# Will this change to a Trainium2 kernel pass its check?

The kernel runs 3 model parts in a row (mamba780, stable3, mt5d) on the 8 cores of one Trainium2 chip. It is written with Tile and Bass and kept as a source tree under src/, which a build step joins into one file. The check builds it, runs it in the instruction-level simulator with the race detector on, and compares the outputs with a reference. The source before the change passes.

## The change

~~~diff
--- a/src/schedule.py
+++ b/src/schedule.py
@@ -32,9 +32,8 @@
         m_load.weights(g, m, ins, at, at.pid)
         s_load.cache(g, s.k, ins["stable3_k_past"], range(1))
         s_vectors = g.stream.vectors("s_vectors", nc.sync, s_load.vectors(s, ins))
-        s_load.cache(g, s.k, ins["stable3_k_past"], range(1, 6))
-        s_load.cache(g, s.k, ins["stable3_k_past"], range(6, 12), (0, 384, 640))
-        s_load.projections(g, s, ins, range(5))
+        s_load.cache(g, s.k, ins["stable3_k_past"], range(1, 12))
+        s_load.projections(g, s, ins)
         switch(g, LOG_EXP)
         at.ready = consts.build(g)
         at.cleared = links.clear(g, m)
@@ -69,7 +68,7 @@
     x.gather(m.y0[:], m.y[:], "R p c -> S p R c")
     nc.gpsimd.dma_start(out=by_core(outs[0][:, :]), in_=m.y0[:])
     with g.section("turn b"):
-        turns.turn("ADADADADADADAD")
+        turns.turn("ADADADADADA")
 def stable(g, m, s, t, at, x, ins, outs, turns):
     nc = g.nc
     with g.section("attention"):
@@ -98,7 +97,8 @@
         scores.rows(g, s, at, 0, scored[0])
         scores.scores(g, s, at, 1)
         scored.append(at.scored)
-        scores.scores(g, s, at, 2)
+        turns.turn("AAA")
+        scores.scores(g, s, at, 2, turns.free)
         softmax.powers(g, s, at, 0)
         scores.rows(g, s, at, 1, scored[1])
         softmax.weights(g, s, at, 0)
--- a/src/stable3/load.py
+++ b/src/stable3/load.py
@@ -8,22 +8,17 @@
         for s in range(2):
             loads.append((p.turn, p.turn[:, i, c.ROT * s:c.ROT * (s + 1)], get(name)[0:1, :].to_broadcast([c.B, c.ROT])))
     return loads
-def projections(g, p, ins, groups):
-    tickets = {}
-    for i in groups:
-        tile, tickets[i] = p.w[i], []
+def projections(g, p, ins):
+    for i, tile in enumerate(p.w):
         for j, name in enumerate(("w_q", "w_k", "w_v")):
             rows = ins["stable3_" + name].rearrange("(p k) c -> p k c", k=c.KT)[:, c.GROUP * i:c.GROUP * (i + 1), :]
-            tickets[i].append(g.stream.load(tile, tile[:, j], rows, run=256))
-    return tickets
-def cache(g, tiles, source, loads=range(2 * c.PAIRS // c.IN_TILE), cuts=(0, c.ROW)):
+            g.stream.load(tile, tile[:, j], rows, run=256)
+def cache(g, tiles, source, loads=range(2 * c.PAIRS // c.IN_TILE)):
     tickets = []
     for first in (c.IN_LOAD * i for i in loads):
         tile, at = tiles[first // c.IN_TILE][:].rearrange("p (m x) -> p m x", x=c.ROW), first % c.IN_TILE
         rows = source[2 * first:2 * (first + c.IN_LOAD)].rearrange("(m q) h (hi lo) e -> (q h hi) m (lo e)", q=2, lo=c.LOW)
-        for a, b in zip(cuts, cuts[1:]):
-            ticket = g.stream.load(tiles[first // c.IN_TILE], tile[:, at:at + c.IN_LOAD, a:b], rows[:, :, a:b])
-        tickets.append(ticket)
+        tickets.append(g.stream.load(tiles[first // c.IN_TILE], tile[:, at:at + c.IN_LOAD, :], rows))
     return tickets
 def head_weights(g, p, ins, pid):
     rows = ins["stable3_w_o"].rearrange("(k p) c -> p k c", p=c.HEAD)
--- a/src/stable3/project.py
+++ b/src/stable3/project.py
@@ -16,7 +16,7 @@
     nc, pe, act, dve = g.nc, g.pe, g.act, g.dve
     nc.scalar.wait_ge(pe.sem, at.qkv)
     at.k_raw = act.up(nc.scalar.copy(p.k_raw[:].rearrange("p h e -> p (h e)"), g.arena.bank(3)[:c.B, :c.OWN]))
-    act.up(nc.scalar.copy(p.v_new[:], g.arena.bank(4)[:c.B, :c.OWN]))
+    at.v_kept = act.up(nc.scalar.copy(p.v_new[:], g.arena.bank(4)[:c.B, :c.OWN]))
     nc.vector.wait_ge(pe.sem, at.qkv)
     at.turned = rotate(g, p, nc.vector, dve, g.arena.bank(2)[:c.B, :c.OWN].rearrange("p (h e) -> p h e", h=c.HEADS), p.q[:, :, c.PAD:c.PAD + c.HEAD], 0)
     g.finished(p.q, p.k_raw, p.v_new, p.turn, p.straight, p.swap, *g.arena.pairs[1:3])
--- a/src/stable3/scores.py
+++ b/src/stable3/scores.py
@@ -1,8 +1,8 @@
 from src.stable3 import config as c
-def scores(g, p, at, n):
+def scores(g, p, at, n, turned=()):
     nc, pe, dve = g.nc, g.pe, g.dve
     banks = g.arena.pairs[n % 2]
-    for ready in at.qb.values():
+    for ready in [*at.qb.values(), *turned]:
         nc.tensor.wait_ge(*ready)
     if n == 1:
         nc.tensor.wait_ge(g.act.sem, at.k_raw)
--- a/src/stable3/softmax.py
+++ b/src/stable3/softmax.py
@@ -4,12 +4,13 @@
 def new_scores(g, p, at):
     nc, pe, act, dve = g.nc, g.pe, g.act, g.dve
     at.mask = dve.up(nc.vector.tensor_scalar(p.mask[:], p.by_side[:].unsqueeze(1).unsqueeze(3).to_broadcast([128, c.LOW, 2, 16]), -c.HIDE, c.HIDE, Alu.mult, Alu.add))
-    ps = g.arena.bank(6)[:, :c.THIRDS]
+    ps = g.arena.bank(4)[:, :c.THIRDS]
+    nc.tensor.wait_ge(act.sem, at.v_kept)
     nc.tensor.wait_ge(dve.sem, at.s_spread)
     done = pe.up(nc.tensor.matmul(ps, p.s_spread[:].rearrange("p q a i l -> p (q a i l)"), p.third[:], start=True, stop=True))
     nc.scalar.wait_ge(pe.sem, done)
     at.new = act.up(nc.scalar.copy(p.new[:], ps))
-    g.finished(p.s_spread, p.third, p.new, p.by_side, p.mask, g.arena.pairs[3])
+    g.finished(p.s_spread, p.third, p.new, p.by_side, p.mask, g.arena.pairs[2])
 def powers(g, p, at, n):
     nc, act, dve = g.nc, g.act, g.dve
     one = slice(n, n + 1)
~~~

## Review

The change takes the column cuts off part of the stable3 key cache loads and the groups argument off projections, and it moves three turns and the PSUM bank of new_scores. What order of calls does src/schedule.py set around them?

~~~text
$ cat -n src/schedule.py | sed -n '1,80p'
1	from types import SimpleNamespace
2	from concourse import mybir
3	import concourse.bass as bass
4	from src.common import consts
5	from src.common.clock import warm
6	from src.common.tables import EXP_TANH, LOG_EXP, switch
7	from src.mamba780 import conv, decay, finish, gate, links, mix
8	from src.mamba780 import load as m_load
9	from src.mamba780 import norm as m_norm
10	from src.mt5d import add_out, cross_attention, forward, own_attention, prepare, source
11	from src.mt5d import load as t_load
12	from src.mt5d import norm as t_norm
13	from src.stable3 import config as sc
14	from src.stable3 import keys, masks, out, project, queries, scores, softmax, values
15	from src.stable3 import load as s_load
16	from src.stable3 import norm as s_norm
17	Engine = mybir.EngineType
18	ORDERED = {Engine.PE, Engine.Activation, Engine.DVE, Engine.Pool}
19	INT32 = mybir.dt.int32
20	def by_core(columns):
21	    return columns.rearrange("t (r c) -> t r c", r=8)
22	def mamba(g, m, s, t, at, x, ins, outs, turns):
23	    nc = g.nc
24	    with g.section("mamba in"):
25	        at.x = g.stream.vectors("m_x", nc.scalar, [(m.x, m.x[:], ins["mamba780_x"][:, :])])
26	        at.early = g.stream.vectors("m_early", nc.scalar, m_load.early(m, ins))
27	        at.rows = g.stream.vectors("rows", nc.scalar, g.vectors.loads)
28	        at.pid = nc.sync.partition_id()
29	        at.late = g.stream.vectors("m_late", nc.sync, m_load.late(m, ins, at.pid))
30	        at.w_pair = g.stream.vectors("m_pair", nc.sync, m_load.pair(m, ins))
31	        m_load.gate(g, m, ins, at)
32	        m_load.weights(g, m, ins, at, at.pid)
33	        s_load.cache(g, s.k, ins["stable3_k_past"], range(1))
34	        s_vectors = g.stream.vectors("s_vectors", nc.sync, s_load.vectors(s, ins))
35	        s_load.cache(g, s.k, ins["stable3_k_past"], range(1, 6))
36	        s_load.cache(g, s.k, ins["stable3_k_past"], range(6, 12), (0, 384, 640))
37	        s_load.projections(g, s, ins, range(5))
38	        switch(g, LOG_EXP)
39	        at.ready = consts.build(g)
40	        at.cleared = links.clear(g, m)
41	        queries.clear(g, s)
42	        masks.masks(g, s, at)
43	        s_norm.constants(g, s, s_vectors)
44	        conv.diagonals(g, m, at, range(3, 5), at.early, 7)
45	        m_norm.norm(g, m, at)
46	        decay.steps(g, m, at)
47	        warm(g, 5, 4)
48	        switch(g, EXP_TANH)
49	        conv.diagonals(g, m, at, range(0, 3), at.late, 6)
50	        at.pair = conv.conv(g, m, at, m.w_pair, at.w_pair, (3, 2), (4, 5))
51	        decay.fade(g, m, at)
52	        at.vectors = g.vectors.turn(g, at.rows, 7)
53	        gate.gate(g, m, at)
54	        links.links(g, m, at)
55	        conv.skips(g, m, at)
56	        at.val = conv.conv(g, m, at, m.w_val, at.w_val, (0, 3), (6, 7))
57	        warm(g, 5, 5)
58	        links.weighted(g, m, at)
59	        warm(g, 5, 3)
60	        mix.mix(g, m, at)
61	        warm(g, 5, 3)
62	        mix.parts(g, m, at)
63	        switch(g, LOG_EXP)
64	    x.deal(m.every[:].bitcast(INT32), m.mine[:].bitcast(INT32), "R p S c -> S p R c")
65	    with g.section("turn a"):
66	        turns.turn("ADADADADADADADAD")
67	    with g.section("mamba out"):
68	        finish.finish(g, m, at)
69	    x.gather(m.y0[:], m.y[:], "R p c -> S p R c")
70	    nc.gpsimd.dma_start(out=by_core(outs[0][:, :]), in_=m.y0[:])
71	    with g.section("turn b"):
72	        turns.turn("ADADADADADADAD")
73	def stable(g, m, s, t, at, x, ins, outs, turns):
74	    nc = g.nc
75	    with g.section("attention"):
76	        own = s_load.residual(g, s, m.y0, nc.gpsimd.partition_id())
77	        s_norm.stats(g, s, at, m.y0)
78	        warm(g, 2, 14, m.y0)
79	        s_norm.norm(g, s, at, m.y0)
80	        warm(g, 2, 6)
~~~

The lines show the cache loads of stable3_k_past on lines 33, 35 and 36, projections for range(5) on line 37, and 8 then 7 pairs of turns. What follows in stable?

~~~text
$ cat -n src/schedule.py | sed -n '80,155p'
80	        warm(g, 2, 6)
81	        project.project(g, s, at)
82	        v_loads = s_load.cache(g, s.v, ins["stable3_v_past"], range(8))
83	        nc.sync.wait_ge(*own)
84	        nc.sync.wait_ge(g.pe.sem, at.h_read)
85	        v_loads += s_load.cache(g, s.v, ins["stable3_v_past"], range(8, 12))
86	        s_load.head_weights(g, s, ins, at.pid)
87	        for names, tiles in ((("w_q", "w_k", "w_v"), (t.wq, t.wk, t.wv)), (("w_ck", "w_cv", "w_cq"), (t.wck, t.wcv, t.wcq))):
88	            t_load.heads(g, ins, at.pid, names, tiles)
89	        s_load.rest_weights(g, s, ins, at.pid)
90	        values.clear(g, s, at)
91	        project.turn(g, s, at)
92	        project.product(g, s, at)
93	        queries.queries(g, s, at)
94	        scores.scores(g, s, at, 0)
95	        scored = [at.scored]
96	        project.spread(g, s, at)
97	        softmax.new_scores(g, s, at)
98	        scores.rows(g, s, at, 0, scored[0])
99	        scores.scores(g, s, at, 1)
100	        scored.append(at.scored)
101	        scores.scores(g, s, at, 2)
102	        softmax.powers(g, s, at, 0)
103	        scores.rows(g, s, at, 1, scored[1])
104	        softmax.weights(g, s, at, 0)
105	        softmax.powers(g, s, at, 1)
106	        scores.rows(g, s, at, 2, at.scored)
107	        softmax.weights(g, s, at, 1)
108	        softmax.powers(g, s, at, 2)
109	        softmax.weights(g, s, at, 2)
110	        nc.sync.wait_ge(g.pe.sem, at.scored)
111	        t_load.rows(g, ins, "mem", t.mem)
112	        values.values(g, s, at, v_loads, 0)
113	        values.values(g, s, at, v_loads, 1)
114	        values.new_weights(g, s, at)
115	        values.values(g, s, at, v_loads, 2)
116	        values.finish(g, s, at)
117	    x.gather(s.every[:, :32 * sc.B].rearrange("p (r h b) -> p r h b", r=8, h=sc.HEADS), s.mix[:], "R p h b -> S p R h b")
118	    src = source.Source(g, t)
119	    with g.section("source"):
120	        prepare.prepare(g, t)
121	        src.turn("ADADAD")
122	    with g.section("head out"):
123	        span = slice(0, sc.HEAD_OUT)
124	        out.add(g, s.y_head, s.x_head, 2, span, out.multiply(g, s, s.wo_head, 2, span))
125	    x.gather(t.x[:], s.y_head[:], "R p c -> S p R c")
126	    with g.section("source keys"):
127	        src.keys(0)
128	        src.keys(1)
129	    return src
130	def decoder(g, s, t, at, x, ins, outs, src):
131	    nc = g.nc
132	    every1, every2 = (e[:].rearrange("p (r t) -> p r t", r=8) for e in (t.every1, t.every2))
133	    with g.section("own attention"):
134	        t_norm.norm(g, t, at, t.x, 0)
135	        nc.sync.wait_ge(g.pe.sem, g.pe.n)
136	        t_load.out_weights(g, ins, "w_o", t.wo)
137	        own_attention.projections(g, t, at)
138	        own_attention.scores(g, t, at)
139	        src.values()
140	        own_attention.mix(g, t, at)
141	    x.gather(every1, t.mix[:], "R p t -> S p R t")
142	    with g.section("clock a"):
143	        warm(g, 7, 13)
144	    mid, tail = slice(0, sc.MID_OUT), slice(sc.MID_OUT, sc.REST_OUT)
145	    with g.section("cross attention"):
146	        halves = add_out.add_out(g, t, at, t.every1, t.wo, t.x, t.x1)
147	        nc.sync.wait_ge(g.pe.sem, at.added)
148	        t_load.out_weights(g, ins, "w_co", t.wco)
149	        for name, tile in (("w_gate", t.wg), ("w_up", t.wu), ("w_down", t.wd)):
150	            t_load.rows(g, ins, name, tile)
151	        t_norm.norm(g, t, at, t.x1, 1, halves)
152	        q = t_norm.project(g, t, at, t.wcq, 3)
153	        t_norm.spread(g, t, at)
154	        t_norm.queries(g, t, at, q, 3)
155	        cross_attention.scores(g, t, at)
~~~

stable scores slices 0, 1, 2 on lines 94, 99, 101; new_scores runs on line 97. The schedule names a turns object with a turn method taking letters, and imports keys from src.stable3. Which banks, sides and tiles does turn in src/stable3/keys.py use and which waits guard them when a new section opens?

~~~text
$ cat -n src/stable3/keys.py | sed -n '1,45p'
1	from src.common.arena import BF16
2	from src.common.clock import warm
3	from src.stable3 import config as c
4	class Keys:
5	    def __init__(self, g, p):
6	        self.g, self.p, self.count, self.free, self.open = g, p, 0, [None, None], None
7	    def turn(self, engines, warm_bank=None):
8	        g = self.g
9	        nc, pe, act, dve = g.nc, g.pe, g.act, g.dve
10	        if self.open is not g.open:
11	            self.open, self.free = g.open, [None, None]
12	        start = self.count // c.TURNS
13	        for letter in engines:
14	            tile, at = self.p.k[self.count // c.TURNS], self.count % c.TURNS
15	            flat = tile[:, 1024 * at:1024 * at + 1024]
16	            side = self.count % 2
17	            ps = g.arena.bank(6 + side, BF16)
18	            if self.free[side]:
19	                nc.tensor.wait_ge(*self.free[side])
20	            for i in range(8):
21	                last = nc.tensor.transpose(ps[:, 128 * i:128 * i + 128], flat[:, 128 * i:128 * i + 128], g.consts.ident[:])
22	            done = pe.up(last)
23	            if warm_bank is not None:
24	                warm(g, warm_bank, 2)
25	            count, engine, copy = (act, nc.scalar, nc.scalar.copy) if letter == "A" else (dve, nc.vector, nc.vector.tensor_copy)
26	            engine.wait_ge(pe.sem, done)
27	            self.free[side] = count.sem, count.up(copy(flat, ps))
28	            self.count += 1
29	        g.finished(g.consts.ident, g.arena.pairs[3], *self.p.k[start:-(-self.count // c.TURNS)])
~~~

The change alters scores to wait for extra turned tickets. What do scores and rows read, wait for and write in src/stable3/scores.py?

~~~text
$ cat -n src/stable3/scores.py | sed -n '1,60p'
1	from src.stable3 import config as c
2	def scores(g, p, at, n):
3	    nc, pe, dve = g.nc, g.pe, g.dve
4	    banks = g.arena.pairs[n % 2]
5	    for ready in at.qb.values():
6	        nc.tensor.wait_ge(*ready)
7	    if n == 1:
8	        nc.tensor.wait_ge(g.act.sem, at.k_raw)
9	    elif n == 2:
10	        nc.tensor.wait_ge(dve.sem, at.st[0])
11	    for i in range(c.IN_THIRD):
12	        pair = c.IN_THIRD * n + i
13	        tile, done = p.k[pair // c.IN_TILE], 0
14	        for j, (first, shifts) in enumerate(c.CUTS):
15	            count, chunk, col = len(shifts), 128 * (5 * (pair % c.IN_TILE) + j), 64 * i + 8 * first
16	            last = nc.tensor.matmul(banks[:, col:col + 8 * count], tile[:, chunk:chunk + 128], p.qb[:, done:done + count, :, 2 * pair:2 * pair + 2],
17	                                    start=(i % 8, j) == (0, 0), stop=(i % 8, j) == (7, 4), skip_group_check=True)
18	            done += count
19	    at.scored = pe.up(last)
20	    g.finished(p.qb, *p.k[2 * n:2 * n + 2], banks)
21	def rows(g, p, at, n, scored):
22	    nc, pe, dve = g.nc, g.pe, g.dve
23	    banks = g.arena.pairs[n % 2]
24	    nc.vector.wait_ge(pe.sem, scored)
25	    for quarter in range(4):
26	        quad = slice(32 * quarter, 32 * quarter + 32)
27	        src = banks[quad, :].rearrange("p (i s a l q) -> p q a s i l", s=c.LOW, a=2, l=2, q=2)[:, quarter // 2, quarter % 2]
28	        at.st[n] = dve.up(nc.vector.transpose(p.st[quad, n, :], src))
29	    g.finished(p.st, banks)
~~~

The change adds at.v_kept in src/stable3/project.py. On which engines and banks do project, turn, product and spread run?

~~~text
$ cat -n src/stable3/project.py | sed -n '1,75p'
1	from concourse import mybir
2	from src.stable3 import config as c
3	Act, Alu, Axis = mybir.ActivationFunctionType, mybir.AluOpType, mybir.AxisListType
4	def project(g, p, at):
5	    nc, pe, act, dve = g.nc, g.pe, g.act, g.dve
6	    nc.tensor.wait_ge(dve.sem, at.ht_dve)
7	    nc.tensor.wait_ge(act.sem, at.ht_act)
8	    for kt in range(c.KT):
9	        tile = p.w[kt // c.GROUP]
10	        for i in range(3):
11	            last = nc.tensor.matmul(g.arena.bank(2 + i)[:c.B, :c.OWN], p.ht[:, kt, :], tile[:, i, kt % c.GROUP, :],
12	                                    start=kt == 0, stop=kt == c.KT - 1)
13	    at.qkv = pe.up(last)
14	    g.finished(p.ht, *p.w, *g.arena.pairs[1:3])
15	def turn(g, p, at):
16	    nc, pe, act, dve = g.nc, g.pe, g.act, g.dve
17	    nc.scalar.wait_ge(pe.sem, at.qkv)
18	    at.k_raw = act.up(nc.scalar.copy(p.k_raw[:].rearrange("p h e -> p (h e)"), g.arena.bank(3)[:c.B, :c.OWN]))
19	    act.up(nc.scalar.copy(p.v_new[:], g.arena.bank(4)[:c.B, :c.OWN]))
20	    nc.vector.wait_ge(pe.sem, at.qkv)
21	    at.turned = rotate(g, p, nc.vector, dve, g.arena.bank(2)[:c.B, :c.OWN].rearrange("p (h e) -> p h e", h=c.HEADS), p.q[:, :, c.PAD:c.PAD + c.HEAD], 0)
22	    g.finished(p.q, p.k_raw, p.v_new, p.turn, p.straight, p.swap, *g.arena.pairs[1:3])
23	def rotate(g, p, engine, count, source, out, i):
24	    shape = [c.B, c.HEADS, 2 * c.ROT]
25	    count.up(engine.tensor_tensor(p.straight[:, i], source[:, :, :2 * c.ROT], p.turn[:, 0, :].unsqueeze(1).to_broadcast(shape), Alu.mult))
26	    for s in range(2):
27	        sin = p.turn[:, 1, c.ROT * s:c.ROT * (s + 1)].unsqueeze(1).to_broadcast([c.B, c.HEADS, c.ROT])
28	        crossed = count.up(engine.tensor_tensor(p.swap[:, i, :, s, :], source[:, :, c.ROT * (1 - s):c.ROT * (2 - s)], sin, Alu.mult))
29	    count.up(engine.tensor_copy(out[:, :, 2 * c.ROT:], source[:, :, 2 * c.ROT:]))
30	    engine.wait_ge(count.sem, crossed)
31	    return count.up(engine.tensor_tensor(out[:, :, :2 * c.ROT], p.straight[:, i], p.swap[:, i].rearrange("p h s r -> p h (s r)"), Alu.add))
32	def product(g, p, at):
33	    nc, act, dve, pool = g.nc, g.act, g.dve, g.pool
34	    nc.gpsimd.wait_ge(act.sem, at.k_raw)
35	    turned = rotate(g, p, nc.gpsimd, pool, p.k_raw[:], p.k_new[:], 1)
36	    nc.gpsimd.wait_ge(pool.sem, turned)
37	    nc.gpsimd.wait_ge(dve.sem, at.turned)
38	    at.product = pool.up(nc.gpsimd.tensor_tensor(p.product[:], p.q[:, :, c.PAD:c.PAD + c.HEAD], p.k_new[:], Alu.mult))
39	    g.finished(p.q, p.k_raw, p.k_new, p.turn, p.straight, p.swap, p.product)
40	def spread(g, p, at):
41	    nc, dve = g.nc, g.dve
42	    nc.vector.wait_ge(g.pool.sem, at.product)
43	    summed = dve.up(nc.vector.tensor_reduce(p.s_new[:], p.product[:], Axis.X, Alu.add))
44	    nc.vector.wait_ge(dve.sem, summed)
45	    shape = [c.B, 2, 16, 2]
46	    new = p.s_new[:].rearrange("p (a l) -> p a l", a=2).unsqueeze(2).to_broadcast(shape)
47	    for q in range(2):
48	        at.s_spread = dve.up(nc.vector.tensor_tensor(p.s_spread[:, q], p.by_seq[:, q].unsqueeze(1).unsqueeze(3).to_broadcast(shape), new, Alu.mult))
49	    g.finished(p.product, p.s_new, p.s_spread, p.by_seq)
~~~

The change moves new_scores from bank 6 to bank 4. What do powers and weights in src/stable3/softmax.py read, and which waits on counts stand there?

~~~text
$ cat -n src/stable3/softmax.py | sed -n '1,70p'
1	from concourse import mybir
2	from src.stable3 import config as c
3	Act, Alu, Axis = mybir.ActivationFunctionType, mybir.AluOpType, mybir.AxisListType
4	def new_scores(g, p, at):
5	    nc, pe, act, dve = g.nc, g.pe, g.act, g.dve
6	    at.mask = dve.up(nc.vector.tensor_scalar(p.mask[:], p.by_side[:].unsqueeze(1).unsqueeze(3).to_broadcast([128, c.LOW, 2, 16]), -c.HIDE, c.HIDE, Alu.mult, Alu.add))
7	    ps = g.arena.bank(6)[:, :c.THIRDS]
8	    nc.tensor.wait_ge(dve.sem, at.s_spread)
9	    done = pe.up(nc.tensor.matmul(ps, p.s_spread[:].rearrange("p q a i l -> p (q a i l)"), p.third[:], start=True, stop=True))
10	    nc.scalar.wait_ge(pe.sem, done)
11	    at.new = act.up(nc.scalar.copy(p.new[:], ps))
12	    g.finished(p.s_spread, p.third, p.new, p.by_side, p.mask, g.arena.pairs[3])
13	def powers(g, p, at, n):
14	    nc, act, dve = g.nc, g.act, g.dve
15	    one = slice(n, n + 1)
16	    nc.vector.wait_ge(dve.sem, max(at.st[n], at.mask))
17	    nc.vector.wait_ge(act.sem, at.new)
18	    top = dve.up(nc.vector.tensor_tensor_reduce(p.st[:, n, :], p.st[:, n, :], p.mask[:].rearrange("p s l i -> p (s l i)"), 1.0, p.new[:, one],
19	                                                Alu.add, Alu.max, p.top[:, one]))
20	    nc.vector.wait_ge(dve.sem, top)
21	    shift = dve.up(nc.vector.tensor_scalar(p.shift_by[:, one], p.top[:, one], -c.SCALE, None, Alu.mult))
22	    nc.scalar.wait_ge(dve.sem, shift)
23	    act.up(nc.scalar.activation(p.e[:, n, :], p.st[:, n, :], Act.Exp, bias=p.shift_by[:, one], scale=c.SCALE, accum_out=p.total[:, one]))
24	    at.powers[n] = act.up(nc.scalar.activation(p.p_new[:, one], p.new[:, one], Act.Exp, bias=p.shift_by[:, one], scale=c.SCALE))
25	    g.finished(p.top, p.st, p.mask, p.shift_by, p.e, p.total, p.p_new, p.new)
26	def weights(g, p, at, n):
27	    nc, act, dve, pool = g.nc, g.act, g.dve, g.pool
28	    one = slice(n, n + 1)
29	    nc.vector.wait_ge(act.sem, at.powers[n])
30	    total = dve.up(nc.vector.tensor_tensor(p.total[:, one], p.total[:, one], p.p_new[:, one], Alu.add))
31	    nc.vector.wait_ge(dve.sem, total)
32	    inverse = dve.up(nc.vector.reciprocal(p.inverse[:, one], p.total[:, one]))
33	    nc.vector.wait_ge(dve.sem, inverse)
34	    scaled = dve.up(nc.vector.tensor_scalar(p.p[:, n, :], p.e[:, n, :], p.inverse[:, one], None, Alu.mult))
35	    at.p_new = dve.up(nc.vector.tensor_tensor(p.p_new[:, one], p.p_new[:, one], p.inverse[:, one], Alu.mult))
36	    nc.vector.wait_ge(dve.sem, scaled)
37	    nc.vector.wait_ge(pool.sem, at.pb_zero)
38	    for quarter in range(4):
39	        quad = slice(32 * quarter, 32 * quarter + 32)
40	        at.pb[n] = dve.up(nc.vector.transpose(p.pb[quad, n, :, :, 2 * quarter:2 * quarter + 2], p.p[quad, n, :].rearrange("p (s x) -> p s x", s=c.LOW)))
41	    g.finished(p.e, p.total, p.p_new, p.inverse, p.p, p.pb)
~~~

The change drops the groups argument, and projections walks the whole list p.w. How long is p.w, and where do the tiles of stable3 lie in src/stable3/plan.py?

~~~text
$ cat -n src/stable3/plan.py | sed -n '1,80p'
1	from src.common.arena import BF16, F32
2	from src.stable3 import config as c
3	class Plan:
4	    def __init__(self, r):
5	        def take(region, name, shape, dtype):
6	            tensor = region.take("s_" + name, shape, dtype)
7	            setattr(self, name, tensor)
8	        keys, values, first, second, third = (x.again() for x in (r.keys, r.values, r.first, r.second, r.third))
9	        self.k = [keys.take(f"s_k{i}", [128, c.IN_TILE * c.ROW], BF16) for i in range(c.PAIRS // c.IN_TILE)]
10	        self.v = [values.take(f"s_v{i}", [128, c.IN_TILE * c.ROW], BF16) for i in range(c.PAIRS // c.IN_TILE)]
11	        self.w = [third.take(f"s_w{i}", [128, 3, c.GROUP, c.OWN], BF16) for i in range(c.KT // c.GROUP)]
12	        take(first, "wo_head", [c.HEAD, 32, c.HEAD_OUT], BF16)
13	        take(first, "wo_rest", [c.HEAD, 32, c.REST_OUT], BF16)
14	        take(r.values.again(49920), "h", [128, c.D], BF16)
15	        take(second, "every", [c.HEAD, 32 * c.B + 32], BF16)
16	        for name, shape, dtype in (
17	            ("gb", [128, 2, c.KT], BF16), ("gain", [128, 2, c.KT], F32), ("turn", [c.B, 2, 2 * c.ROT], BF16),
18	            ("sums", [128, 3], F32), ("weights", [128, 3], F32), ("mean", [128, 1], F32), ("sq", [128, 2], F32), ("var", [128, 1], F32), ("mean2", [128, 1], F32),
19	            ("log", [128, 1], F32), ("rstd", [128, 1], F32),
20	            ("ht", [128, c.KT, c.B], BF16), ("q", [c.B, c.HEADS, 2 * c.PAD + c.HEAD], BF16), ("k_new", [c.B, c.HEADS, c.HEAD], BF16), ("straight", [c.B, 2, c.HEADS, 2 * c.ROT], F32), ("swap", [c.B, 2, c.HEADS, 2, c.ROT], F32), ("k_raw", [c.B, c.HEADS, c.HEAD], F32),
21	            ("v_new", [c.B, c.OWN], BF16), ("s_new", [c.B, c.HEADS], F32),
22	            ("new", [128, c.THIRDS], F32), ("top", [128, c.THIRDS], F32), ("shift_by", [128, c.THIRDS], F32), ("total", [128, c.THIRDS], F32),
23	            ("p_new", [128, c.THIRDS], F32), ("inverse", [128, c.THIRDS], F32),
24	            ("by_seq", [c.B, 2, 16], F32),
25	            ("third", [c.B, c.THIRDS], F32),
26	            ("by_pair", [128, 16, 2], F32),
27	            ("by_head", [128, 2, 2], F32),
28	            ("by_side", [128, 2], F32),
29	            ("x_head", [c.B, c.HEAD_OUT], BF16), ("x_rest", [c.B, c.REST_OUT], BF16),
30	        ):
31	            take(r.rest, name, shape, dtype)
32	        work = r.third.again()
33	        for name, shape, dtype in (
34	            ("product", [c.B, c.HEADS, c.HEAD], F32), ("s_spread", [c.B, 2, 2, 16, 2], F32), ("qb", [128, 12, c.HEADS, c.B], BF16),
35	            ("mask", [128, c.LOW, 2, 16], F32), ("st", [128, c.THIRDS, c.SPAN], F32), ("e", [128, c.THIRDS, c.SPAN], BF16), ("p", [128, c.THIRDS, c.SPAN], BF16),
36	            ("pb", [128, c.THIRDS, c.LOW, c.IN_THIRD, 2 * c.HEADS], BF16), ("p_spread", [128, c.THIRDS, 32], F32),
37	            ("new_diag", [c.B, c.HEADS, c.B], BF16), ("mix", [c.HEAD, c.HEADS, c.B], BF16),
38	            ("y_head", [c.B, c.HEAD_OUT], BF16), ("y_rest", [c.B, c.REST_OUT], BF16),
39	        ):
40	            take(work, name, shape, dtype)
41	        self.spare = work
42	        self.gaps = [second, first, r.rest]
~~~

The turns number 16, 14 before and 16, 11, 3 after, so turns 27 to 29 run in attention through banks 7, 6, 7, with both free tickets on act; new_scores takes bank 4. Hazards: earlier users of banks 6 and 7, later users of bank 4, k[5] bytes, engine blocking. Who uses each bank?

~~~text
$ grep -rnE 'bank\(|pairs\[|ident|warm\(' src/stable3
src/stable3/norm.py:39:        ps = g.arena.bank(bank)
src/stable3/norm.py:41:            turned = nc.tensor.matmul(ps[:, c.B * i:c.B * i + c.B], p.h[:, kt::c.KT], k.ident[:, 32:], start=True, stop=True)
src/stable3/norm.py:50:    g.finished(y0, p.mean, p.h, p.rstd, p.gain, p.ht, k.ident, g.arena.pairs[0], g.arena.pairs[2], g.arena.pairs[3])
src/stable3/queries.py:14:        ps = g.arena.bank(bank, BF16)[:, :2 * c.HEADS * c.B]
src/stable3/queries.py:20:                last = nc.tensor.transpose(ps[:, first:first + c.B], p.q[:, h, c.PAD + d:c.PAD + d + 128], k.ident[:c.B, :c.B])
src/stable3/queries.py:25:    g.finished(p.q, p.qb, k.ident, g.arena.pairs[0], g.arena.pairs[2])
src/stable3/masks.py:6:    ident = k.ident32[:]
src/stable3/masks.py:7:    nc.vector.wait_ge(pool.sem, at.ready["ident32"])
src/stable3/masks.py:9:        dve.up(nc.vector.tensor_reduce(out, ident[:c.B, :c.B].rearrange(pattern, n=c.THIRDS, q=2), axis, Alu.add))
src/stable3/masks.py:12:        dve.up(nc.vector.tensor_reduce(one, ident.rearrange("p (q a i l) -> p q i a l", q=2, a=2, l=2)[:, a], Axis.XY, Alu.add))
src/stable3/masks.py:14:        dve.up(nc.vector.tensor_reduce(one, ident.rearrange("p (q a i l) -> p a l q i", q=2, a=2, l=2)[:, a], Axis.XY, Alu.add))
src/stable3/masks.py:15:    side = dve.up(nc.vector.tensor_reduce(p.by_side[:], ident.rearrange("p (x l) -> p l x", l=2), Axis.X, Alu.add))
src/stable3/masks.py:18:    g.finished(p.by_seq, p.third, p.by_pair, p.by_head, p.by_side, p.weights, k.ident32)
src/stable3/values.py:17:    ps = g.arena.bank(6)[:c.B, :c.HEADS]
src/stable3/values.py:21:    at.new_diag = dve.up(nc.vector.tensor_tensor(p.new_diag[:], k.ident32[:c.B, :c.B].unsqueeze(1).to_broadcast(shape), ps.unsqueeze(2).to_broadcast(shape), Alu.mult))
src/stable3/values.py:22:    g.finished(p.p_spread, p.by_pair, p.p_new, p.by_head, p.new_diag, k.ident32, g.arena.pairs[3])
src/stable3/values.py:25:    mix = g.arena.bank(5)[:, :c.HEADS * c.B].rearrange("p (h b) -> p b h", h=c.HEADS)
src/stable3/values.py:38:    g.finished(p.pb, *p.v[2 * n:2 * n + 2], g.arena.pairs[2])
src/stable3/values.py:41:    mix = g.arena.bank(5)[:c.HEAD, :c.HEADS * c.B].rearrange("p (h b) -> p h b", h=c.HEADS)
src/stable3/values.py:48:    g.finished(p.v_new, p.new_diag, p.mix, g.arena.pairs[2])
src/stable3/project.py:11:            last = nc.tensor.matmul(g.arena.bank(2 + i)[:c.B, :c.OWN], p.ht[:, kt, :], tile[:, i, kt % c.GROUP, :],
src/stable3/project.py:14:    g.finished(p.ht, *p.w, *g.arena.pairs[1:3])
src/stable3/project.py:18:    at.k_raw = act.up(nc.scalar.copy(p.k_raw[:].rearrange("p h e -> p (h e)"), g.arena.bank(3)[:c.B, :c.OWN]))
src/stable3/project.py:19:    act.up(nc.scalar.copy(p.v_new[:], g.arena.bank(4)[:c.B, :c.OWN]))
src/stable3/project.py:21:    at.turned = rotate(g, p, nc.vector, dve, g.arena.bank(2)[:c.B, :c.OWN].rearrange("p (h e) -> p h e", h=c.HEADS), p.q[:, :, c.PAD:c.PAD + c.HEAD], 0)
src/stable3/project.py:22:    g.finished(p.q, p.k_raw, p.v_new, p.turn, p.straight, p.swap, *g.arena.pairs[1:3])
src/stable3/scores.py:4:    banks = g.arena.pairs[n % 2]
src/stable3/scores.py:23:    banks = g.arena.pairs[n % 2]
src/stable3/softmax.py:7:    ps = g.arena.bank(6)[:, :c.THIRDS]
src/stable3/softmax.py:12:    g.finished(p.s_spread, p.third, p.new, p.by_side, p.mask, g.arena.pairs[3])
src/stable3/out.py:5:    ps = g.arena.bank(bank)[:, :cols.stop - cols.start]
src/stable3/out.py:9:    g.finished(p.every, weights, g.arena.pairs[bank // 2])
src/stable3/out.py:13:    g.dve.up(g.nc.vector.tensor_tensor(y[:, cols], g.arena.bank(bank)[:c.B, :cols.stop - cols.start], x[:, cols], Alu.add))
src/stable3/out.py:14:    g.finished(y, x, g.arena.pairs[bank // 2])
src/stable3/keys.py:17:            ps = g.arena.bank(6 + side, BF16)
src/stable3/keys.py:21:                last = nc.tensor.transpose(ps[:, 128 * i:128 * i + 128], flat[:, 128 * i:128 * i + 128], g.consts.ident[:])
src/stable3/keys.py:24:                warm(g, warm_bank, 2)
src/stable3/keys.py:29:        g.finished(g.consts.ident, g.arena.pairs[3], *self.p.k[start:-(-self.count // c.TURNS)])
~~~

The earlier lines place p.k in keys and p.w and work in third. Which banks and waits does src/stable3/queries.py use before the moved turns?

~~~text
$ cat -n src/stable3/queries.py | sed -n '1,60p'
1	from src.common.arena import BF16
2	from src.stable3 import config as c
3	ENGINES = "DADDAD"
4	def clear(g, p):
5	    g.pool.up(g.nc.gpsimd.memset(p.q[:], 0.0))
6	    g.finished(p.q)
7	def queries(g, p, at):
8	    nc, k, pe, act, dve = g.nc, g.consts, g.pe, g.act, g.dve
9	    shifts = [d for _, cut in c.CUTS for d in cut]
10	    free = {}
11	    nc.tensor.wait_ge(dve.sem, at.turned)
12	    for i, letter in enumerate(ENGINES):
13	        bank = (0, 1, 5)[i % 3]
14	        ps = g.arena.bank(bank, BF16)[:, :2 * c.HEADS * c.B]
15	        if bank in free:
16	            nc.tensor.wait_ge(*free[bank])
17	        for j, d in enumerate(shifts[2 * i:2 * i + 2]):
18	            for h in range(c.HEADS):
19	                first = c.B * (c.HEADS * j + h)
20	                last = nc.tensor.transpose(ps[:, first:first + c.B], p.q[:, h, c.PAD + d:c.PAD + d + 128], k.ident[:c.B, :c.B])
21	        done = pe.up(last)
22	        count, engine, copy = (act, nc.scalar, nc.scalar.copy) if letter == "A" else (dve, nc.vector, nc.vector.tensor_copy)
23	        engine.wait_ge(pe.sem, done)
24	        free[bank] = at.qb[letter] = count.sem, count.up(copy(p.qb[:, 2 * i:2 * i + 2].rearrange("p i h b -> p (i h b)"), ps))
25	    g.finished(p.q, p.qb, k.ident, g.arena.pairs[0], g.arena.pairs[2])
~~~

Bank 4 is now written by new_scores after v_kept. Which banks does src/stable3/values.py write after it, and what does it wait for?

~~~text
$ cat -n src/stable3/values.py | sed -n '1,80p'
1	from concourse import mybir
2	from src.stable3 import config as c
3	Alu = mybir.AluOpType
4	def clear(g, p, at):
5	    nc, pe, pool = g.nc, g.pe, g.pool
6	    nc.gpsimd.wait_ge(pe.sem, at.qkv)
7	    at.pb_zero = pool.up(nc.gpsimd.memset(p.pb[:], 0.0))
8	    pool.up(nc.gpsimd.memset(p.every[:, 32 * c.B:], 0.0))
9	    g.finished(p.pb, p.every)
10	def new_weights(g, p, at):
11	    nc, k, pe, dve = g.nc, g.consts, g.pe, g.dve
12	    shape = [128, c.THIRDS, 32]
13	    nc.vector.wait_ge(dve.sem, at.p_new)
14	    pairs = p.by_pair[:].rearrange("p i q -> p (i q)").unsqueeze(1).to_broadcast(shape)
15	    spread = dve.up(nc.vector.tensor_tensor(p.p_spread[:], pairs, p.p_new[:].unsqueeze(2).to_broadcast(shape), Alu.mult))
16	    nc.tensor.wait_ge(dve.sem, spread)
17	    ps = g.arena.bank(6)[:c.B, :c.HEADS]
18	    done = pe.up(nc.tensor.matmul(ps, p.p_spread[:].rearrange("p n i -> p (n i)"), p.by_head[:].rearrange("p a l -> p (a l)"), start=True, stop=True))
19	    nc.vector.wait_ge(pe.sem, done)
20	    shape = [c.B, c.HEADS, c.B]
21	    at.new_diag = dve.up(nc.vector.tensor_tensor(p.new_diag[:], k.ident32[:c.B, :c.B].unsqueeze(1).to_broadcast(shape), ps.unsqueeze(2).to_broadcast(shape), Alu.mult))
22	    g.finished(p.p_spread, p.by_pair, p.p_new, p.by_head, p.new_diag, k.ident32, g.arena.pairs[3])
23	def values(g, p, at, tickets, n):
24	    nc, pe, dve = g.nc, g.pe, g.dve
25	    mix = g.arena.bank(5)[:, :c.HEADS * c.B].rearrange("p (h b) -> p b h", h=c.HEADS)
26	    nc.tensor.wait_ge(dve.sem, at.pb[n])
27	    for i in range(c.IN_THIRD):
28	        pair = c.IN_THIRD * n + i
29	        if pair % c.IN_LOAD == 0:
30	            nc.tensor.wait_ge(*tickets[pair // c.IN_LOAD])
31	        tile = p.v[pair // c.IN_TILE]
32	        for s in range(c.LOW):
33	            first, edge = c.ROW * (pair % c.IN_TILE) + c.HEAD * s, (pair % c.IN_LOAD, s) == (c.IN_LOAD - 1, c.LOW - 1)
34	            cols = c.HEAD if edge else 128
35	            last = nc.tensor.matmul(mix[:cols, 2 * pair:2 * pair + 2, :], tile[:, first:first + cols], p.pb[:, n, s, i, :],
36	                                    start=(pair, s) == (0, 0), stop=False, skip_group_check=True)
37	    pe.up(last)
38	    g.finished(p.pb, *p.v[2 * n:2 * n + 2], g.arena.pairs[2])
39	def finish(g, p, at):
40	    nc, pe, act, dve = g.nc, g.pe, g.act, g.dve
41	    mix = g.arena.bank(5)[:c.HEAD, :c.HEADS * c.B].rearrange("p (h b) -> p h b", h=c.HEADS)
42	    nc.tensor.wait_ge(dve.sem, at.new_diag)
43	    for h in range(c.HEADS):
44	        last = nc.tensor.matmul(mix[:, h, :], p.v_new[:, c.HEAD * h:c.HEAD * h + c.HEAD], p.new_diag[:, h, :], start=False, stop=h == 3, skip_group_check=True)
45	    done = pe.up(last)
46	    nc.vector.wait_ge(pe.sem, done)
47	    dve.up(nc.vector.tensor_copy(p.mix[:], mix))
48	    g.finished(p.v_new, p.new_diag, p.mix, g.arena.pairs[2])
~~~

The schedule calls s_norm.stats and norm in attention before project. Which banks does src/stable3/norm.py use, and is each read ordered before the moved turns write banks 6 and 7?

~~~text
$ cat -n src/stable3/norm.py | sed -n '1,80p'
1	from concourse import mybir
2	from src.common.arena import BF16
3	from src.stable3 import config as c
4	Act, Alu, Axis = mybir.ActivationFunctionType, mybir.AluOpType, mybir.AxisListType
5	def constants(g, p, ticket):
6	    nc, pool = g.nc, g.pool
7	    nc.gpsimd.wait_ge(*ticket)
8	    pool.up(nc.gpsimd.tensor_scalar(p.turn[:, 1, :c.ROT], p.turn[:, 1, :c.ROT], -1.0, None, Alu.mult))
9	    pool.up(nc.gpsimd.tensor_copy(p.gain[:], p.gb[:]))
10	    g.finished(p.turn, p.gain, p.gb)
11	def stats(g, p, at, y0):
12	    nc, k, act, dve, pool = g.nc, g.consts, g.act, g.dve, g.pool
13	    x = y0[:].rearrange("p r c -> p (r c)")
14	    sums = at.arrived = dve.up(nc.vector.tensor_reduce(p.sums[:], x.rearrange("p (i c) -> p i c", i=3), Axis.X, Alu.add))
15	    nc.vector.wait_ge(dve.sem, sums)
16	    mean = dve.up(nc.vector.scalar_tensor_tensor(p.sums[:], p.sums[:], 1.0, p.weights[:], Alu.mult, Alu.mult, accum_out=p.mean[:]))
17	    for i, span in enumerate((slice(0, c.REPEAT), slice(c.REPEAT, c.INNER))):
18	        squares = act.up(nc.scalar.activation(p.h[:, span], x[:, span], Act.Square, accum_out=p.sq[:, i:i + 1]))
19	    nc.vector.wait_ge(dve.sem, mean)
20	    square = dve.up(nc.vector.tensor_tensor(p.mean2[:], p.mean[:], p.mean[:], Alu.mult))
21	    nc.vector.wait_ge(act.sem, squares)
22	    var = dve.up(nc.vector.scalar_tensor_tensor(p.var[:], p.sq[:, 0:1], 2.0, p.sq[:, 1:2], Alu.mult, Alu.add))
23	    nc.vector.wait_ge(dve.sem, var)
24	    var = dve.up(nc.vector.scalar_tensor_tensor(p.var[:], p.var[:], 1.0 / c.D, p.mean2[:], Alu.mult, Alu.subtract))
25	    nc.scalar.wait_ge(dve.sem, var)
26	    log = act.up(nc.scalar.activation(p.log[:], p.var[:], Act.Ln, bias=k.eps6[:]))
27	    nc.scalar.wait_ge(act.sem, log)
28	    at.rstd = act.up(nc.scalar.activation(p.rstd[:], p.log[:], Act.Exp, scale=-0.5))
29	    g.finished(y0, p.sums, p.weights, p.mean, p.h, p.sq, p.var, p.mean2, p.log, p.rstd, k.eps6)
30	PARTS = ((0, "D", range(0, 5)), (1, "A", range(5, 10)), (5, "D", range(10, 15)), (7, "A", range(15, 18)), (6, "D", range(18, c.KT)))
31	def norm(g, p, at, y0):
32	    nc, k, pe, act, dve = g.nc, g.consts, g.pe, g.act, g.dve
33	    x = y0[:].rearrange("p r c -> p (r c)")
34	    nc.vector.wait_ge(act.sem, at.rstd)
35	    for out, cols in ((slice(0, c.INNER), slice(0, c.INNER)), (slice(c.INNER, c.D), slice(0, c.REPEAT))):
36	        at.h = dve.up(nc.vector.tensor_scalar(p.h[:, out], x[:, cols], p.mean[:], p.rstd[:], Alu.add, Alu.mult))
37	    nc.tensor.wait_ge(dve.sem, at.h)
38	    for bank, letter, tiles in PARTS:
39	        ps = g.arena.bank(bank)
40	        for i, kt in enumerate(tiles):
41	            turned = nc.tensor.matmul(ps[:, c.B * i:c.B * i + c.B], p.h[:, kt::c.KT], k.ident[:, 32:], start=True, stop=True)
42	        at.h_read = pe.up(turned)
43	        (nc.scalar if letter == "A" else nc.vector).wait_ge(pe.sem, at.h_read)
44	        for i, kt in enumerate(tiles):
45	            src, gain, bias = ps[:, c.B * i:c.B * i + c.B], p.gain[:, 0, kt:kt + 1], p.gain[:, 1, kt:kt + 1]
46	            if letter == "A":
47	                at.ht_act = act.up(nc.scalar.activation(p.ht[:, kt, :], src, Act.Identity, scale=gain, bias=bias))
48	            else:
49	                at.ht_dve = dve.up(nc.vector.tensor_scalar(p.ht[:, kt, :], src, gain, bias, Alu.mult, Alu.add))
50	    g.finished(y0, p.mean, p.h, p.rstd, p.gain, p.ht, k.ident, g.arena.pairs[0], g.arena.pairs[2], g.arena.pairs[3])
~~~

norm reads bank 7 on scalar and bank 6 on vector; project's tensor waits for ht_act and ht_dve, then queries uses 0, 1, 5, and values only 5 and 6. Banks look ordered. The turn and load counts depend on constants. What are TURNS, IN_TILE, IN_LOAD, PAIRS, KT, GROUP, CUTS and ROW in src/stable3/config.py?

~~~text
$ cat -n src/stable3/config.py | sed -n '1,50p'
1	B = 96
2	PAIRS = B // 2
3	D = 2560
4	INNER, REPEAT = 1536, 1024
5	KT = D // 128
6	GROUP = 4
7	HEADS = 4
8	HEAD = 80
9	ROT = 10
10	LOW = 8
11	ROW = HEAD * LOW
12	OWN = HEADS * HEAD
13	EPS = 1e-6
14	SCALE = 0.111803399
15	HEAD_OUT, MID_OUT, TAIL_OUT = 96, 96, 128
16	REST_OUT = MID_OUT + TAIL_OUT
17	THIRDS, IN_THIRD = 3, 16
18	SPAN = 32 * LOW
19	HIDE = -1e30
20	PAD = 112
21	IN_TILE = 8
22	IN_LOAD = 4
23	TURNS = IN_TILE * ROW // 1024
24	CUTS = []
25	for _j in range(5):
26	    _first, _last = 128 * _j // HEAD, (128 * _j + 127) // HEAD
27	    CUTS.append((_first, [128 * _j - HEAD * s for s in range(_first, _last + 1)]))
~~~

No hazard named earlier fires on the lines read: tile k[5], banks 4, 6 and 7, and engine order. Does the check agree?

## Verdict

1. The change moves turns 27 to 29 into attention, moves new_scores from bank 6 to bank 4 and makes cache loads uncut.
2. Turn coverage: config.py gives TURNS = 8*640//1024 = 5 and six key tiles, so 30 turns; 16+11+3 = 30. Turns 27 to 29 touch k[5], which scores(2) reads after waiting for both free act counts; scores(0) and scores(1) read k[0] to k[3].
3. Banks 7 and 6: norm reads them on scalar and vector; project waits for ht_act and ht_dve on tensor first. Turn 29 waits for turn 27's copy. new_weights reuses bank 6 after scores(2) waited for turn 28.
4. Bank 4: project's v_new copy is covered by v_kept; queries and values use bank 5. The copy to p.new precedes powers, whose vector work precedes pb[0] and values.
5. Blocking: tensor issues the turns after scores(1); scalar's AAA needs tensor alone and stands before powers; st[0] comes from rows(0), queued earlier on vector. No cycle.
6. Loads: KT/GROUP = 5 equals range(5).
7. Section edges: finished lists k[5], ident and pairs[3]. The heaviest risk, k[5] in place, is ordered.

Forecast: passes.

## The check

~~~text
tile_stack_mamba780_stable3_mt5d.py: 43 modules, 1546 lines
Relative error of output 0 in the simulator: 3.768e-03
Relative error of output 1 in the simulator: 4.823e-03
Relative error of output 2 in the simulator: 7.770e-03
1 passed
~~~

## What the pass rests on

The check answered that the changed kernel passes, with relative errors of 3.768e-03, 4.823e-03 and 7.770e-03. The choice tried is the turned wait in scores(2). Does removing it alone leave the scalar copies into k[5] unordered with the matmuls that read it?

The turned wait makes tensor wait in scores(2) for the scalar copies of turns 28 and 29, which rewrite the last two 1024-column chunks of k[5] in place. Turn 27's copy is already awaited by turn 29 through free[1]. Without the wait, the waits on qb and st[0] name earlier work that does not follow those two copies, so the matmuls on k[5] may read a chunk while scalar writes it. The race detector should report a read and a write on s_k5.

~~~diff
--- a/src/schedule.py
+++ b/src/schedule.py
@@ -98,7 +98,7 @@
         scores.scores(g, s, at, 1)
         scored.append(at.scored)
         turns.turn("AAA")
-        scores.scores(g, s, at, 2, turns.free)
+        scores.scores(g, s, at, 2)
         softmax.powers(g, s, at, 0)
         scores.rows(g, s, at, 1, scored[1])
         softmax.weights(g, s, at, 0)
~~~

Likely a data race: RaceCondition on s_k5, between the scalar copy of turn 28 or 29 in keys.py line 27 and a tensor matmul of scores(2) in scores.py, with no build refusal.

~~~text
tile_stack_mamba780_stable3_mt5d.py: 43 modules, 1546 lines
E   concourse.bass_interp.WorkerRaceCondition: Worker process crashed during simulation: 1 (exit code 1), 2 (exit code 1), 3 (exit code 1), 4 (exit code 1), 5 (exit code 1), 6 (exit code 1), 7 (exit code 1), 8 (exit code 1)
E   Worker 1 raised bass_rust.RaceCondition: Single-core race (core 0)
E   READ(timed_kernel/s_k5_160) without proper synchronization with prior op WRITE(timed_kernel/s_k5_160) which is Activation instruction #72, but this READ is only synchronized with Activation instructions through #71.
E   Prior Instruction I-1636 : ACT TensorCopy wait:S[pe]>=74 out=[dt.bfloat16@timed_kernel/s_k5_160_set+3072:[[5120, 128], [1, 1024]]] in=[dt.bfloat16@pair3_set:[[2048, 128], [1, 1024]]]  update:S[act]++1 layer=timed_kernel
E   Current Instruction I-1715 :  PE Matmult out=[dt.float32@pair0_set+816:[[1024, 128], [1, 16]]] in=[dt.bfloat16@timed_kernel/s_qb_210_set+3928:[[4608, 128], [96, 8], [1, 2]], dt.bfloat16@timed_kernel/s_k5_160_set+3072:[[5120, 128], [1, 128]]] start_tensor_calc=False stop_tensor_calc=False tile_size=(128, 128) tile_position=(0, 0)  layer=timed_kernel
E   Prior WRITE AP: PhysicalAccessPattern(ap=[[5120, 128], [1, 1024]], offset=3072, dtype=dt.bfloat16, dynamic_ap_info=None, memref='timed_kernel/s_k5_160', memsetref='timed_kernel/s_k5_160_set', shape_register=None, bass_ap=None)
E   Current READ AP: PhysicalAccessPattern(ap=[[5120, 128], [1, 128]], offset=3072, dtype=dt.bfloat16, dynamic_ap_info=None, memref='timed_kernel/s_k5_160', memsetref='timed_kernel/s_k5_160_set', shape_register=None, bass_ap=None)
E   Shadow view of prior WRITE:1463
E   Shadow view of current READ:1424
E   Prior Instruction Traceback:
E     File "test_sim_stack_mamba780_stable3_mt5d.py", line 1161, in test_tile_stack_mamba780_stable3_mt5d
E       _rtest()
E     File "test_sim_stack_mamba780_stable3_mt5d.py", line 867, in test_tile_stack_mamba780_stable3_mt5d
E       _ret = tile_stack_mamba780_stable3_mt5d_kernel(tc, ins, outs)
E     File "src/main.py:33, in tile_stack_mamba780_stable3_mt5d_kernel
E       schedule__run(g, m, s, t, common_exchange__Exchange(cc), ins, outs)
E     File "src/schedule.py:188, in schedule__run
E       src = schedule__stable(g, m, s, t, at, x, ins, outs, turns)
E     File "src/schedule.py:100, in schedule__stable
E       turns.turn("AAA")
E     File "src/stable3/keys.py:27, in turn
E       self.free[side] = count.sem, count.up(copy(flat, ps))
E   Current Instruction Traceback:
E     File "test_sim_stack_mamba780_stable3_mt5d.py", line 1161, in test_tile_stack_mamba780_stable3_mt5d
E       _rtest()
E     File "test_sim_stack_mamba780_stable3_mt5d.py", line 867, in test_tile_stack_mamba780_stable3_mt5d
E       _ret = tile_stack_mamba780_stable3_mt5d_kernel(tc, ins, outs)
E     File "src/main.py:33, in tile_stack_mamba780_stable3_mt5d_kernel
E       schedule__run(g, m, s, t, common_exchange__Exchange(cc), ins, outs)
E     File "src/schedule.py:188, in schedule__run
E       src = schedule__stable(g, m, s, t, at, x, ins, outs, turns)
E     File "src/schedule.py:101, in schedule__stable
E       stable3_scores__scores(g, s, at, 2)
E     File "src/stable3/scores.py:16, in stable3_scores__scores
E       last = nc.tensor.matmul(banks[:, col:col + 8 * count], tile[:, chunk:chunk + 128], p.qb[:, done:done + count, :, 2 * pair:2 * pair + 2],
E   caused by RuntimeError: in instruction I-1715: OpDebugInfo(OpDebugInfoData { op_name: None, tensorizer_id: None, filename: Some("tile_stack_mamba780_stable3_mt5d.py"), lineno: Some(1086), bass_funcname: Some("stable3_scores__scores"), kernel_name: Some("test_tile_stack_mamba780_stable3_mt5d:timed_kernel"), 
E   (The other workers' errors are in this exception's `raised`, and on stderr.)
1 failed
~~~

## Why

In the changed kernel, keys.py rewrites chunks of k[5] in place on scalar during turns 27 to 29, inside the attention section. scores(2) then reads that tile on tensor, after waiting on the act semaphore for both entries of turns.free, the copies of turns 28 and 29. Turn 29 already waits for turn 27's copy. With turns.free removed from the call, the run ended in RaceCondition on s_k5: a matmul read offset 3072, written by turn 28's copy, Activation instruction #72, while synchronized only through #71. The runs do not isolate v_kept or the move to bank 4.

In these runs, the matmuls of scores on key tiles rewritten in place held when the copies stood in an earlier section or were waited for, and failed when copies shared their section without that wait.

Read before the verdict: src/schedule.py:1-80, src/schedule.py:80-155, src/stable3/keys.py:1-45, src/stable3/scores.py:1-60, src/stable3/project.py:1-75, src/stable3/softmax.py:1-70, src/stable3/plan.py:1-80, src/stable3/queries.py:1-60, src/stable3/values.py:1-80, src/stable3/norm.py:1-80, src/stable3/config.py:1-50.
